# Will this change to a Trainium2 kernel pass its check?

The kernel runs 3 model parts in a row (loftr, citri, dsdec) on the 8 cores of one Trainium2 chip. It is written with Tile and Bass and kept as a source tree under src/, which a build step joins into one file. The check builds it, runs it in the instruction-level simulator with the race detector on, and compares the outputs with a reference. The source before the change passes.

## The change

~~~diff
--- a/src/dsdec/load.py
+++ b/src/dsdec/load.py
@@ -13,9 +13,9 @@
 def early(k):
     return by_heads(k, "w_uk") + whole(k, "w_kv", "dsdec_w_kv") + halves(k, "w_qd", "dsdec_w_q")
 def middle(k):
-    return by_heads(k, "w_uv") + halves(k, "w_gate", "dsdec_w_gate") + whole(k, "w_od", "dsdec_w_o")
+    return by_heads(k, "w_uv") + halves(k, "w_gate", "dsdec_w_gate")
 def late(k):
-    return halves(k, "w_upd", "dsdec_w_up")
+    return whole(k, "w_od", "dsdec_w_o") + halves(k, "w_upd", "dsdec_w_up")
 def last(k):
     down, at, out = k.ins["dsdec_w_down"][:, :].rearrange("(r x) n -> x r n", r=8), 0, []
     for m, size in enumerate(PIECES):
--- a/src/dsdec/run.py
+++ b/src/dsdec/run.py
@@ -3,7 +3,7 @@
 from src.common.names import ACT
 from src.common.sync import Section
 from src.dsdec import absorb, cache, context, ffn, fresh, merge, project, scores
-PIECES = range(12, 15)
+PIECES = range(10, 15)
 LATS = " ".join(f"lat{b}" for b in range(6))
 def turn_cache(k, name, numbers, engines=("act", "dve")):
     with Section(k, name, **cache.touched(numbers, engines)) as s:
@@ -16,14 +16,14 @@
         absorb.fill(k, s, *names)
 def query(k):
     with Section(k, "dsdec_query",
-                 pe="ones land_hsum parts w_sq mean16 squeezed w_ex sqT ident hT1 w_qd0 w_qd1 w_kv qn ukT qnT qr lat5 "
+                 pe="ones land_hsum parts w_sq mean16 squeezed w_ex sqT ident hT1 w_qd0 w_qd1 w_kv qn ukT qnT qr lat4 "
                     "b0 b1 b2 b3 b4 b5 b6 b7",
                  act="vecs2 squeezed gate xdT sqT qnT msg_q latT b1 b2 b5 b6",
                  dve="parts mean vecs2 mean16 gate gls y48 x48 xdT hT1 small qn kvs turns qc qs qr msg_q b0 b1 b3 b4 b7",
                  pool="small half") as s:
         last, gate = pool.run(k, s)
         s.early(last, "w_down0 w_down1 w_down2 w_down3")
-        cache.piece(k, s, 11, "act", bank=2)
+        cache.piece(k, s, 9, "act", bank=2)
         warm.spin(k, 3, bank=5)
         absorb.run(k, s, *project.run(k, s, finish.kept(k, s, gate)))
 def wait_for_queries(k):
--- a/src/loftr/norm_in.py
+++ b/src/loftr/norm_in.py
@@ -24,8 +24,7 @@
         affine = turn.affine_act if c > 1 else turn.affine_dve
         marks.append(affine(k, s, out[:, c, :], views[c // 2][:, c % 2, :], of(k, gain, c), of(k, bias, c)))
     return marks[1], marks[3]
-def run(k, s, *vectors):
-    a, b = normed(k, s, k["xa"][:, :], k["xb"][0:SIDE, :], k["xna"][:, :], k["xnb"][0:SIDE, :])
+def first(k, s, a, b, *vectors):
     wait(k.nc.scalar, *vectors)
     return turned(k, s, k["xna"], k["xnb"], k["hT"], "loftr_g_a", "loftr_b_a", (0, 1), a, b)
 
--- a/src/loftr/run.py
+++ b/src/loftr/run.py
@@ -4,6 +4,7 @@
 from src.common.sync import Section
 from src.dsdec import cache
 from src.loftr import attn_out, handover, keys, mix, mlp, norm_in, query, state
+from src.loftr.config import SIDE
 def front(k):
     with Section(k, "loftr_front",
                  pe="ones vec_rows tap_rows xna xnb hT ident pick bias w_k w_v ka kb vxa vxb b0 b1 b2 b3 b4 b5 b6 b7",
@@ -12,12 +13,14 @@
                  pool="stat_a stat_b half") as s:
         warm.prime(k, s, ACT.Exp)
         warm.spin(k, 8, bank=6)
+        normed = norm_in.normed(k, s, k["xa"][:, :], k["xb"][0:SIDE, :], k["xna"][:, :], k["xnb"][0:SIDE, :])
         early = vectors.turn(k, s, vectors.FIRST, "vec_rows", "vecs", 7)
-        warm.spin(k, 6, bank=6)
+        warm.spin(k, 5, bank=6)
+        keys.biases(k)
+        warm.spin(k, 7, bank=6)
+        ready = norm_in.first(k, s, *normed, early)
+        warm.spin(k, 2, bank=6)
         s.early(vectors.turn(k, s, vectors.TAPS, "tap_rows", "taps", 7, early), "taps")
-        keys.biases(k)
-        warm.spin(k, 4, bank=6)
-        ready = norm_in.run(k, s, early)
         warm.spin(k, 2, bank=6)
         keys.run(k, s, ready)
 def queries(k):
@@ -25,7 +28,7 @@
         query.run(k, s)
 def middle(k):
     with Section(k, "loftr_middle",
-                 pe="land_state ident sx qT mixa mixb mixT xa xb pick bias x2na x2nb h2T hidT xT_lo xT_hi un lat4 lat5 ones vec_rows2 "
+                 pe="land_state ident sx qT mixa mixb mixT xa xb pick bias x2na x2nb h2T hidT xT_lo xT_hi un lat3 lat4 ones vec_rows2 "
                     "b0 b1 b2 b3 b4 b5 b6 b7",
                  act="primed half sx mixT x2a x2b vecs h2T hidT xT_hi edges cstat un hTc vecs2 latT b0 b1 b2 b3 b4 b5 b6 b7",
                  dve="sx inv mixa mixb mixT stats statsb stat_a stat_b x2na x2nb vecs h2T x2a x2b ident taps diag_a xT_lo edges "
@@ -37,11 +40,10 @@
         def piece(*numbers, bank=None):
             for i in numbers:
                 pieces.append(cache.piece(k, s, i, "act", pieces[-1] if pieces else (), bank))
-        mixed = mix.run(k, s, state_in, lambda *read: (attn_out.start(k, *state_in, *read), piece(8), warm.spin(k, 2, bank=6)))
-        h2, x2 = attn_out.run(k, s, mixed, lambda: (warm.spin(k, 3, bank=6), piece(9), warm.spin(k, 3, bank=6)))
+        mixed = mix.run(k, s, state_in, lambda *read: (attn_out.start(k, *state_in, *read), piece(6), warm.spin(k, 2, bank=6)))
+        h2, x2 = attn_out.run(k, s, mixed, lambda: (warm.spin(k, 3, bank=6), piece(7), warm.spin(k, 3, bank=6)))
         hidden = mlp.up(k, s, h2)
-        taps.by_dve(k, s, 0)
-        diag = taps.by_dve(k, s, 1)
+        diag = taps.by_dve(k, s, 0)
         mlp.biases(k, x2)
         vectors.turn(k, s, vectors.SECOND, "vec_rows2", "vecs2", 3, hidden[3])
         y = {("a", 0): mlp.down(k, s, "a", 0, hidden), ("b", 0): mlp.down(k, s, "b", 0), ("a", 1): mlp.down(k, s, "a", 1)}
@@ -58,7 +60,7 @@
         last = conv.convolve(k, s, 3)
         s.early(last, "diag_b")
         warm.spin(k, 3, bank=4)
-        piece(10, bank=5)
+        piece(8, bank=5)
         warm.spin(k, 3, bank=4)
         conv.turned(k, s, *conv.normed(k, s, first, last))
         for mark in (turned, y["b", 1]):
--- a/src/schedule.py
+++ b/src/schedule.py
@@ -50,14 +50,15 @@
     loftr.front(k)
     taps.by_pool(k, 2)
     gather(k, 0, k["land_state"][:, :, :], k["part"][:, :])
-    taps.by_pool(k, 3)
+    for c in (3, 1):
+        taps.by_pool(k, c)
     k.stream.pause("land_state")
     up, down = loftr_load.weights(k, "w_mup", "w_mdown")
     lat = dsdec_load.cache(k)
     k.stream.run("stream_loftr2", [up, down, *lat[5:]])
     k.stream.run("stream_citri", citri_load.weights(k))
     loftr.queries(k)
-    dsdec.turn_cache(k, "cache_a", range(0, 8))
+    dsdec.turn_cache(k, "cache_a", range(0, 6))
     loftr.middle(k)
     rows_from_first(k, 2, k["x48"][:, :, :].rearrange("p c t -> p (c t)"), k["x48s"][:, :, :].rearrange("p c t -> p (c t)"))
     rows_to_first(k, 4, [(lambda r: k.rows0[r], k["y0a"][:, :]), (lambda r: k.tail0[r], k["y0b"][0:32, :])], [k.rows0, k.tail0])
@@ -68,8 +69,9 @@
     gather(k, 1, k["land_hsum"][:, :], k["msg_hsum"][:, :], "R p f -> S (R p) f")
     dsdec.fill(k, "hT1", "sqT", "msg_q", "q32", "p32")
     rows_from_first(k, 3, k["y48"][:, :, :].rearrange("p c t -> p (c t)"), k["y48s"][:, :, :].rearrange("p c t -> p (c t)"), last=True)
+    k.stream.run("stream_gate", dsdec_load.middle(k))
     k.stream.pause("y48")
-    k.stream.run("stream_middle", dsdec_load.middle(k) + dsdec_load.late(k))
+    k.stream.run("stream_up", dsdec_load.late(k))
 def last_layer(k):
     dsdec.turn_uk(k)
     dsdec.query(k)
~~~

## Review

How do src/dsdec/run.py's sections use pieces and what tiles do they declare?

~~~text
$ cat -n src/dsdec/run.py | sed -n '1,75p'
1	from src.citri import finish, pool
2	from src.common import warm
3	from src.common.names import ACT
4	from src.common.sync import Section
5	from src.dsdec import absorb, cache, context, ffn, fresh, merge, project, scores
6	PIECES = range(12, 15)
7	LATS = " ".join(f"lat{b}" for b in range(6))
8	def turn_cache(k, name, numbers, engines=("act", "dve")):
9	    with Section(k, name, **cache.touched(numbers, engines)) as s:
10	        cache.pieces(k, s, numbers, engines)
11	def turn_uk(k):
12	    with Section(k, "dsdec_uk", pe="w_uk ident b6 b7", act="ukT b7", dve="ukT b6") as s:
13	        cache.keys_up(k, s)
14	def fill(k, *names):
15	    with Section(k, "fill_" + names[0], pool=" ".join(names)) as s:
16	        absorb.fill(k, s, *names)
17	def query(k):
18	    with Section(k, "dsdec_query",
19	                 pe="ones land_hsum parts w_sq mean16 squeezed w_ex sqT ident hT1 w_qd0 w_qd1 w_kv qn ukT qnT qr lat5 "
20	                    "b0 b1 b2 b3 b4 b5 b6 b7",
21	                 act="vecs2 squeezed gate xdT sqT qnT msg_q latT b1 b2 b5 b6",
22	                 dve="parts mean vecs2 mean16 gate gls y48 x48 xdT hT1 small qn kvs turns qc qs qr msg_q b0 b1 b3 b4 b7",
23	                 pool="small half") as s:
24	        last, gate = pool.run(k, s)
25	        s.early(last, "w_down0 w_down1 w_down2 w_down3")
26	        cache.piece(k, s, 11, "act", bank=2)
27	        warm.spin(k, 3, bank=5)
28	        absorb.run(k, s, *project.run(k, s, finish.kept(k, s, gate)))
29	def wait_for_queries(k):
30	    lists = cache.touched(PIECES)
31	    with Section(k, "dsdec_wait", pe=lists["pe"] + " pick bias2 squeezed w_ex xsel b0 b1 b3",
32	                 act=lists["act"] + " primed half b0 b3", dve=lists["dve"] + " xdT xsel xs yb ls yls sig y0p b1") as s:
33	        gate = pool.rows(k, s)
34	        s.early(gate, "sig")
35	        warm.prime(k, s, ACT.Exp)
36	        merge.residual(k, s)
37	        s.early(finish.own(k, s, gate), "y1")
38	        cache.pieces(k, s, PIECES)
39	def score(k):
40	    with Section(k, "dsdec_score", pe="ones q32 qd latT rotT new newT rotn rotnT ident b0 b1 b2 b3",
41	                 act="land_q land_k junk q32 qd p small b2", pool="small half",
42	                 dve="land_q land_k q32 small turns kc ks rotn g_c new newT rotnT dots owner spread b1 b2 b3") as s:
43	        ready, dense = scores.operands(k, s)
44	        new = fresh.normed(k, s)
45	        warm.spin(k, 2, bank=0)
46	        scores.past(k, s, 0, ready[0])
47	        turned = fresh.turned(k, s, *new)
48	        past = scores.past(k, s, 1, ready[1])
49	        scores.softmax(k, s, past, scores.new(k, s, dense, turned))
50	        warm.spin(k, 6, bank=0)
51	def attend(k):
52	    with Section(k, "dsdec_context", pe=f"p spread spreadT p32 new ctx ident {LATS} b0 b4 b5 b6",
53	                 act="spreadT primed half b5", dve="p32 ctx small msg_c b0 b4 b6") as s:
54	        context.run(k, s)
55	        warm.prime(k, s, ACT.Silu)
56	def values(k):
57	    with Section(k, "dsdec_values", pe="ones land_c w_uv b1 b7", dve="mixTd b1") as s:
58	        warm.spin(k, 11)
59	        merge.values(k, s)
60	def out(k):
61	    with Section(k, "dsdec_out", pe="ones land_m w_od b2 b7", dve="xs x2s x2s16 b2") as s:
62	        warm.spin(k, 11)
63	        s.early(merge.project(k, s), "x2s16")
64	def ffn_up(k):
65	    with Section(k, "dsdec_up", pe="ones ident land_x h2Td w_gate0 w_gate1 w_upd0 w_upd1 fold small hidd b2 b3 b4 b5 b6 b7",
66	                 act="land_x junk small gated b5", pool="small half",
67	                 dve="vecs2 h2Td small gated hidd hidTd b2 b3 b4 b5 b6") as s:
68	        warm.spin(k, 11)
69	        ffn.up(k, s)
70	def ffn_down(k):
71	    with Section(k, "dsdec_down", pe="ones land_h w_downd b1 b7", dve="ys x2s b1") as s:
72	        warm.spin(k, 11)
73	        ffn.down(k, s)
~~~

The schedule calls dsdec.turn_cache and dsdec_load.cache. This look is to find which latent tile and bank each cache piece reads and writes, and which waits it makes, in the cache module imported by the dsdec sections.

~~~text
$ cat -n src/dsdec/cache.py | sed -n '1,60p'
1	from src.common import warm
2	from src.common.sync import wait
3	from src.dsdec.config import LATC, OWN_HEADS, PASTC, ROT, SEQS
4	BANK, SPIN = {"dve": 6, "act": 7}, 4
5	PIECES = [(b, c) for b in range(SEQS) for c in range(0, LATC, 2)] + [(b, LATC) for b in range(0, SEQS, 2)]
6	def piece(k, s, i, engine, last=(), bank=None):
7	    nc, (b, c) = k.nc, PIECES[i]
8	    rows = ROT if c == LATC else 128
9	    ps = k.bank16(bank or BANK[engine])[0:rows, :].rearrange("p (x s e) -> p x s e", x=2, s=PASTC)
10	    wait(nc.tensor, *last)
11	    for x in range(2):
12	        for n in range(PASTC):
13	            source = k["rot"][:, b + x, n, :] if c == LATC else k[f"lat{b}"][:, n, 128 * (c + x):128 * (c + x) + 128]
14	            m = nc.tensor.transpose(ps[:, x, n, :], source, k["ident"][:, :])
15	    m = s.pe(m)
16	    out = k["rotT"][:, b:b + 2, :] if c == LATC else k["latT"][:, b, c:c + 2, :]
17	    ps = ps.rearrange("p x s e -> p x (s e)")
18	    if engine == "act":
19	        wait(nc.scalar, m)
20	        return (s.act(nc.scalar.copy(out, ps)),)
21	    wait(nc.vector, m)
22	    return (s.dve(nc.vector.tensor_copy(out, ps)),)
23	def pieces(k, s, numbers, engines=("act", "dve")):
24	    last = dict.fromkeys(engines, ())
25	    for n, i in enumerate(numbers):
26	        engine = engines[n % len(engines)]
27	        last[engine] = piece(k, s, i, engine, last[engine])
28	        warm.spin(k, 2, bank=SPIN)
29	    return last
30	def touched(numbers, engines=("act", "dve")):
31	    out = {"pe": {"ident", "ones", f"b{SPIN}"}}
32	    for n, i in enumerate(numbers):
33	        (b, c), engine = PIECES[i], engines[n % len(engines)]
34	        out["pe"] |= {"rot" if c == LATC else f"lat{b}", f"b{BANK[engine]}"}
35	        out.setdefault(engine, set()).update({"rotT" if c == LATC else "latT", f"b{BANK[engine]}"})
36	    return {engine: " ".join(sorted(names)) for engine, names in out.items()}
37	def keys_up(k, s):
38	    nc, marks = k.nc, []
39	    for h in range(OWN_HEADS):
40	        ps = k.bank16(BANK["act"] - h)[:, 0:512]
41	        for c in range(LATC):
42	            m = nc.tensor.transpose(ps[:, 128 * c:128 * c + 128], k["w_uk"][:, c, h, :], k["ident"][:, :])
43	        marks.append(s.pe(m))
44	    wait(nc.scalar, marks[1])
45	    s.act(nc.scalar.copy(k["ukT"][:, 0, :], k.bank16(BANK["act"])[:, 0:512]))
46	    wait(nc.vector, marks[1])
47	    s.dve(nc.vector.tensor_copy(k["ukT"][:, 1, :], k.bank16(BANK["act"] - 1)[:, 0:512]))
~~~

Cache pieces 10 to 14 are enumerated by line 5 of src/dsdec/cache.py. The change reorders loftr_front and renumbers the cache pieces of loftr_middle. This look is to find the full source of both sections before the change and what stands ahead of each moved step.

~~~text
$ cat -n src/loftr/run.py | sed -n '1,80p'
1	from src.citri import conv, taps
2	from src.common import vectors, warm
3	from src.common.names import ACT
4	from src.common.sync import Section
5	from src.dsdec import cache
6	from src.loftr import attn_out, handover, keys, mix, mlp, norm_in, query, state
7	def front(k):
8	    with Section(k, "loftr_front",
9	                 pe="ones vec_rows tap_rows xna xnb hT ident pick bias w_k w_v ka kb vxa vxb b0 b1 b2 b3 b4 b5 b6 b7",
10	                 act="primed half hT vecs kma kea kmb keb vxa part b1 b4",
11	                 dve="xa xb stats statsb stat_a stat_b xna xnb vecs hT kma kmb kea keb ka kb vxb part b0 b2 b3 b5 b7",
12	                 pool="stat_a stat_b half") as s:
13	        warm.prime(k, s, ACT.Exp)
14	        warm.spin(k, 8, bank=6)
15	        early = vectors.turn(k, s, vectors.FIRST, "vec_rows", "vecs", 7)
16	        warm.spin(k, 6, bank=6)
17	        s.early(vectors.turn(k, s, vectors.TAPS, "tap_rows", "taps", 7, early), "taps")
18	        keys.biases(k)
19	        warm.spin(k, 4, bank=6)
20	        ready = norm_in.run(k, s, early)
21	        warm.spin(k, 2, bank=6)
22	        keys.run(k, s, ready)
23	def queries(k):
24	    with Section(k, "loftr_query", pe="hT w_q b2 b3", act="qm qe", dve="vecs b_q1 qm qe qT b2 b3") as s:
25	        query.run(k, s)
26	def middle(k):
27	    with Section(k, "loftr_middle",
28	                 pe="land_state ident sx qT mixa mixb mixT xa xb pick bias x2na x2nb h2T hidT xT_lo xT_hi un lat4 lat5 ones vec_rows2 "
29	                    "b0 b1 b2 b3 b4 b5 b6 b7",
30	                 act="primed half sx mixT x2a x2b vecs h2T hidT xT_hi edges cstat un hTc vecs2 latT b0 b1 b2 b3 b4 b5 b6 b7",
31	                 dve="sx inv mixa mixb mixT stats statsb stat_a stat_b x2na x2nb vecs h2T x2a x2b ident taps diag_a xT_lo edges "
32	                     "cstats cstat un hTc vecs2 b0 b1 b2 b3 b4 b5 b6 b7",
33	                 pool="stat_a stat_b cstat half xT_lo xT_hi x48s") as s:
34	        state_in = state.run(k, s)
35	        warm.prime(k, s, ACT.Gelu_apprx_tanh)
36	        pieces = []
37	        def piece(*numbers, bank=None):
38	            for i in numbers:
39	                pieces.append(cache.piece(k, s, i, "act", pieces[-1] if pieces else (), bank))
40	        mixed = mix.run(k, s, state_in, lambda *read: (attn_out.start(k, *state_in, *read), piece(8), warm.spin(k, 2, bank=6)))
41	        h2, x2 = attn_out.run(k, s, mixed, lambda: (warm.spin(k, 3, bank=6), piece(9), warm.spin(k, 3, bank=6)))
42	        hidden = mlp.up(k, s, h2)
43	        taps.by_dve(k, s, 0)
44	        diag = taps.by_dve(k, s, 1)
45	        mlp.biases(k, x2)
46	        vectors.turn(k, s, vectors.SECOND, "vec_rows2", "vecs2", 3, hidden[3])
47	        y = {("a", 0): mlp.down(k, s, "a", 0, hidden), ("b", 0): mlp.down(k, s, "b", 0), ("a", 1): mlp.down(k, s, "a", 1)}
48	        _, low = handover.run(k, s, 0, y["a", 0], y["b", 0])
49	        y["b", 1] = mlp.down(k, s, "b", 1)
50	        s.early(("pe", s.count["pe"]), "w_o w_mup w_mdown")
51	        conv.convolve(k, s, 0, low, diag)
52	        turned, high = handover.run(k, s, 1, y["a", 1], y["b", 1])
53	        for half, ready in enumerate((low, high)):
54	            handover.kept(k, s, half, ready)
55	        first = conv.convolve(k, s, 1)
56	        s.early(first, "diag_a")
57	        conv.convolve(k, s, 2, high)
58	        last = conv.convolve(k, s, 3)
59	        s.early(last, "diag_b")
60	        warm.spin(k, 3, bank=4)
61	        piece(10, bank=5)
62	        warm.spin(k, 3, bank=4)
63	        conv.turned(k, s, *conv.normed(k, s, first, last))
64	        for mark in (turned, y["b", 1]):
65	            s.early(mark, "y0a y0b")
~~~

The change splits norm_in.run into a call of normed and a function named first. This look is to find what normed and turned wait for, and which engines they use.

~~~text
$ cat -n src/loftr/norm_in.py | sed -n '1,40p'
1	from src.common import norms, turn
2	from src.common.sync import wait
3	from src.common.vectors import of
4	from src.loftr.config import EPS, ROWS, SIDE, TOKENS
5	def normed(k, s, xa, xb, outa, outb, ready_a=(), ready_b=()):
6	    root_a = norms.statistics(k, s, [xa], k["stats"], k["stat_a"][:, :], EPS, [ready_a])
7	    root_b = norms.statistics(k, s, [xb], k["statsb"][0:SIDE], k["stat_b"][0:SIDE, :], EPS, [ready_b])
8	    a = norms.centre(k, s, outa, xa, k["stat_a"], root_a)
9	    b = norms.centre(k, s, outb, xb, k["stat_b"][0:SIDE], root_b)
10	    return a, b
11	def turned(k, s, a, b, out, gain, bias, banks, ready_a, ready_b):
12	    nc, marks = k.nc, []
13	    views = [k.bank16(bank)[:, 0:2 * TOKENS].rearrange("p (c t) -> p c t", c=2) for bank in banks]
14	    wait(nc.tensor, ready_a)
15	    for c in range(4):
16	        nc.tensor.transpose(views[c // 2][:, c % 2, 0:ROWS], a[:, 128 * c:128 * c + 128], k["ident"][:, :])
17	    wait(nc.tensor, ready_b)
18	    for c in range(4):
19	        t = nc.tensor.transpose(views[c // 2][:, c % 2, ROWS:TOKENS], b[0:SIDE, 128 * c:128 * c + 128],
20	                                k["ident"][0:SIDE, 0:SIDE])
21	        if c % 2:
22	            wait(nc.scalar if c == 3 else nc.vector, s.pe(t))
23	    for c in range(4):
24	        affine = turn.affine_act if c > 1 else turn.affine_dve
25	        marks.append(affine(k, s, out[:, c, :], views[c // 2][:, c % 2, :], of(k, gain, c), of(k, bias, c)))
26	    return marks[1], marks[3]
27	def run(k, s, *vectors):
28	    a, b = normed(k, s, k["xa"][:, :], k["xb"][0:SIDE, :], k["xna"][:, :], k["xnb"][0:SIDE, :])
29	    wait(k.nc.scalar, *vectors)
30	    return turned(k, s, k["xna"], k["xnb"], k["hT"], "loftr_g_a", "loftr_b_a", (0, 1), a, b)
~~~

How does Section order tiles across sections, and what does s.early release?

~~~text
$ cat -n src/common/sync.py | sed -n '1,80p'
1	ENGINES = ("pe", "act", "dve", "pool")
2	def lines(tc):
3	    return {e: tc.alloc_semaphore(f"line_{e}") for e in ENGINES}
4	class Section:
5	    def __init__(self, k, name, **uses):
6	        self.k, self.uses, self.done = k, uses, {}
7	        self.count = dict.fromkeys(ENGINES, 0)
8	        self.guard = k.tc.tile_critical(name=name, done=self.done)
9	    def __enter__(self):
10	        self.guard.__enter__()
11	        return self
12	    def __exit__(self, *error):
13	        if error[0] is None:
14	            for e, names in self.uses.items():
15	                assert self.count[e], f"{e} has no mark"
16	                self.early((self.k.lines[e], self.count[e]), names)
17	            assert all(e in self.uses for e in ENGINES if self.count[e]), "an engine's tensors are not listed"
18	        return self.guard.__exit__(*error)
19	    def early(self, mark, names):
20	        mark = (self.k.lines.get(mark[0], mark[0]), mark[1]) if isinstance(mark[0], str) else mark
21	        self.done.setdefault(mark, []).extend(self.k[n][:] for n in names.split())
22	    def _mark(self, engine, inst):
23	        self.count[engine] += 1
24	        inst.then_inc(self.k.lines[engine], 1)
25	        return self.k.lines[engine], self.count[engine]
26	    def pe(self, inst):
27	        return self._mark("pe", inst)
28	    def act(self, inst):
29	        return self._mark("act", inst)
30	    def dve(self, inst):
31	        return self._mark("dve", inst)
32	    def pool(self, inst):
33	        return self._mark("pool", inst)
34	def wait(engine, *marks):
35	    for sem, count in marks:
36	        engine.wait_ge(sem, count)
~~~

The front section now turns taps after norm_in. This look is to find what vectors.turn writes, which bank and engine it uses, what its last argument waits for and what it returns.

~~~text
$ cat -n src/common/vectors.py | sed -n '1,80p'
1	from src.common.arena import Slot
2	from src.common.names import BF16, F32
3	from src.common.sync import wait
4	EARLY = {"loftr_g_a": 4, "loftr_b_a": 4, "loftr_b_q": 4, "loftr_g_m": 4, "loftr_b_m": 4, "loftr_b_mup": 8}
5	LATE = {"citri_g_a0": 8, "citri_b_a0": 8, "citri_b_up0": 16, "citri_b_down0": 8, "citri_b_sq0": 1, "citri_b_ex0": 8,
6	        "citri_ls0": 8, "dsdec_g_a": 16, "dsdec_g_m": 16, "spare": 1}
7	ROWS = EARLY | LATE
8	FIRST, SECOND = sum(EARLY.values()), sum(LATE.values())
9	TAPS = 11 * 8
10	BIAS = [("loftr_b_k", 0), ("loftr_b_v", 0), ("loftr_b_o", 0), ("loftr_b_mdown", 0), ("citri_b_down0", 0),
11	        ("citri_b_down0", 512), ("citri_b_ex0", 0), ("citri_b_ex0", 512)]
12	def slots():
13	    c = "const"
14	    return [
15	        Slot("vec_rows", (128, 128), BF16, c, 2816, "load", "keys"),
16	        Slot("vec_rows2", (128, 128), BF16, c, 256, "load", "mlp"),
17	        Slot("tap_rows", (128, 128), BF16, c, 3072, "load", "taps"),
18	        Slot("vecs", (128, FIRST), F32, c, 3328, "load", "end"),
19	        Slot("vecs2", (128, SECOND), F32, c, 3456, "load", "end"),
20	        Slot("taps", (128, TAPS), F32, c, 3840, "load", "mlp"),
21	        Slot("bias", (4, 512), BF16, c, 4256, "load", "mlp"),
22	        Slot("bias2", (4, 512), BF16, c, 1536, "load", "own_gate"),
23	    ]
24	def of(k, name, i=0, count=1):
25	    at = i
26	    for n, rows in ROWS.items():
27	        if n == name:
28	            break
29	        at += rows
30	    tile, at = ("vecs", at) if name in EARLY else ("vecs2", at - FIRST)
31	    return k[tile][:, at:at + count]
32	def add_bias(k, out, name, i=0, rows=128, cols=slice(0, 512)):
33	    r = BIAS.index((name, 512 * i))
34	    return k.nc.tensor.matmul(out, k["pick"][:, r % 4, 0:rows], k[table(r)][:, cols], start=True, stop=False)
35	def table(r):
36	    return "bias" if r < 4 else "bias2"
37	def rows(k, slot, names):
38	    out, at = [], 0
39	    for name in names:
40	        source = k.ins["citri_b_sq0" if name == "spare" else name][:].rearrange("(r c) -> r c", c=128)
41	        out.append((slot, k[slot][at:at + ROWS[name], :], source))
42	        at += ROWS[name]
43	    return out
44	def bias_rows(k, which):
45	    return [(table(r), k[table(r)][r % 4:r % 4 + 1, :], k.ins[BIAS[r][0]][BIAS[r][1]:BIAS[r][1] + 512].rearrange("(r c) -> r c", r=1))
46	            for r in which]
47	def taps(k):
48	    return [("tap_rows", k["tap_rows"][0:TAPS, :], k.ins["citri_taps0"][:, :].rearrange("j (c e) -> (j c) e", e=128))]
49	def turn(k, s, rows, source, out, bank, *ready):
50	    nc, turned = k.nc, k.bank16(bank)
51	    wait(nc.tensor, *ready)
52	    wait(nc.vector, s.pe(nc.tensor.transpose(turned[:, 0:rows], k[source][0:rows, :], k["ident"][0:rows, 0:rows])))
53	    return s.dve(nc.vector.tensor_copy(k[out][:, :], turned[:, 0:rows]))
~~~

In loftr_front, the DVE copy into vecs would now follow the centring instead of preceding it. How do the norms statistics and centre order one DVE instruction behind another?

~~~text
$ cat -n src/common/norms.py | sed -n '1,60p'
1	from src.common.names import ALU
2	from src.common.sync import wait
3	def statistics(k, s, pieces, stats, out, eps, ready=()):
4	    v, rows = k.nc.vector, out.shape[0]
5	    for i, piece in enumerate(pieces):
6	        wait(v, *(ready[i] if ready else ()))
7	        m = s.dve(v.bn_stats(stats[:, 6 * i:6 * i + 6], piece))
8	    wait(v, m)
9	    m = s.dve(v.bn_aggr(out, stats[:, 0:6 * len(pieces)]))
10	    wait(v, m)
11	    m = s.dve(v.tensor_scalar(out[:, 1:2], out[:, 1:2], eps, None, ALU.add))
12	    return root(k, s, out[:, 1:2], out[:, 1:2], k["half"][0:rows, 0:1], m)
13	def root(k, s, out, x, half, *ready):
14	    wait(k.nc.gpsimd, *ready)
15	    return s.pool(k.nc.gpsimd.tensor_tensor(out, x, half, ALU.pow))
16	def centre(k, s, out, x, stat, *ready):
17	    wait(k.nc.vector, *ready)
18	    return s.dve(k.nc.vector.tensor_scalar(out, x, stat[:, 0:1], stat[:, 1:2], ALU.subtract, ALU.mult))
~~~

src/common/norms.py lines 8 and 10 make DVE wait for its own marks between a write and a dependent read, so program order was not relied on there. Does turn.affine_dve make DVE wait before it reads vecs?

~~~text
$ cat -n src/common/turn.py | sed -n '1,40p'
1	from src.common.names import ACT, ALU
2	def affine_dve(k, s, out, x, gain, bias):
3	    return s.dve(k.nc.vector.tensor_scalar(out, x, gain, bias, ALU.mult, ALU.add))
4	def affine_act(k, s, out, x, gain, bias):
5	    return s.act(k.nc.scalar.activation(out, x, ACT.Identity, bias=bias, scale=gain))
~~~

src/common/turn.py line 3 makes no wait, and the DVE wait at src/loftr/norm_in.py line 22 is on a PE mark that follows the centring. This look is to find what the docs say of a DVE read behind a DVE write in program order.

~~~text
$ grep -rnE 'same engine|same-engine|read-after-write|RAW|in program order|earlier write|scalar operand.*(early|before)|pipelin.*DVE|DVE.*pipelin' docs/trainium-docs/engines
(library or docs, not printed)
~~~

docs/trainium-docs/engines/02-vector-engine.md lines 313 to 325 say that the drain after a DVE operation is no fence for a read behind a write. This look is to find which operand kinds are unsafe and what makes the order safe.

~~~text
$ cat -n docs/trainium-docs/engines/02-vector-engine.md | sed -n '318,366p'
(library or docs, not printed)
~~~

Line 325 of 02-vector-engine.md reports stale reads measured on trn2 under relaxed ordering, where one DVE operation directly follows another without a semaphore: where a reduced statistic serves the next operation as its scalar operand, and where the second operation copies the end of the tile that the first one wrote. A semaphore, another DVE operation in between or strict ordering cures them. The query section writes b_q1, qm and qT on DVE, and src/loftr/run.py line 24 lists them. Does src/loftr/query.py wait for its own DVE marks before reading what DVE wrote?

~~~text
$ cat -n src/loftr/query.py | sed -n '1,40p'
1	from src.common.names import ACT, ALU
2	from src.common.sync import wait
3	from src.common.vectors import of
4	from src.loftr.config import CHUNKS, TOKENS
5	def run(k, s):
6	    nc = k.nc
7	    v = nc.vector
8	    plus = s.dve(v.tensor_scalar(k["b_q1"][:, :], of(k, "loftr_b_q", 0, 4), 1.0, None, ALU.add))
9	    out = [k.bank(b)[:, 0:2 * TOKENS].rearrange("p (c t) -> p c t", c=2) for b in (2, 3)]
10	    done, expd = {}, {}
11	    for i in range(CHUNKS):
12	        for j in range(CHUNKS):
13	            m = nc.tensor.matmul(out[i // 2][:, i % 2, :], k["w_q"][:, j, 128 * i:128 * i + 128], k["hT"][:, j, :], start=j == 0,
14	                                 stop=j == CHUNKS - 1, skip_group_check=True)
15	        if i % 2:
16	            done[i // 2] = s.pe(m)
17	    for half in range(2):
18	        wait(v, done[half])
19	        for i in (2 * half, 2 * half + 1):
20	            m = s.dve(v.tensor_scalar(k["qm"][:, i, :], out[half][:, i % 2, :], of(k, "loftr_b_q", i), 0.0, ALU.add, ALU.min))
21	        wait(nc.scalar, m)
22	        part = slice(2 * half, 2 * half + 2)
23	        expd[half] = s.act(nc.scalar.activation(k["qe"][:, part, :], k["qm"][:, part, :], ACT.Exp))
24	    wait(v, plus)
25	    for half in range(2):
26	        wait(v, expd[half])
27	        for i in (2 * half, 2 * half + 1):
28	            s.dve(v.scalar_tensor_tensor(k["qT"][:, i, :], out[half][:, i % 2, :], k["b_q1"][:, i:i + 1], k["qe"][:, i, :],
29	                                         ALU.add, ALU.max))
~~~

src/loftr/query.py line 24 makes DVE wait for its own mark plus before line 28 reads b_q1. The early mark in norm_in goes to nc.scalar. The spins in loftr_front are regrouped around the tap turn. This look is to find which engine warm.spin and warm.prime use, and whether either one makes a wait or a mark that could cover the vecs copy.

~~~text
$ grep -rnE . src/common/warm.py
1:from src.common.names import F32
2:def spin(k, count, bank=7):
3:    one = k["ones"][:, 0:1]
4:    for _ in range(count):
5:        k.nc.tensor.matmul(k.bank(bank), one.to_broadcast([128, 128]), one.to_broadcast([128, 512]), start=True, stop=True)
6:def prime(k, s, func):
7:    assert k["half"].dtype == F32
8:    return s.act(k.nc.scalar.activation(k["primed"][:, :], k["half"][:, :], func))
~~~

src/common/warm.py showed that spin and prime make no wait. Does the changed kernel report a race between the DVE copy into vecs and affine_dve?

## Verdict

1. In loftr_front, the change puts normed ahead of the turn of vec_rows and the turn of taps behind norm_in.
2. Before, the DVE copy into vecs (vectors.py 53) preceded the centring (norms.py 18). PE waited for the centring marks, and DVE waited for PE (norm_in.py 14, 17, 22), so the copy was proved complete before affine_dve read vecs.
3. Now the copy follows both centrings. PE's transposes wait for earlier DVE counts, first() gives the early mark to nc.scalar alone, and the tap turn's PE wait on early comes later. spin makes no wait (warm.py), nor does affine_dve (turn.py 3).
4. The vector-engine page, line 325, reports stale reads in two measured cases of two DVE operations in a row without a semaphore (trn2, relaxed ordering), and affine_dve comes next on DVE after the copy; norms.py 8 and 10 and query.py 24 wait for DVE's own marks. This weighs most. The detector's rule for one engine was not read, so its report is likely, not proven.
5. The renumbered cache pieces match the declared tiles: 6 and 7 read lat3, 8 and 9 read lat4, and from 10 on touched lists lat5 or rot (cache.py 5, 34).

Forecast: data race.

## The check

~~~text
tile_stack_loftr_citri_dsdec.py: 47 modules, 1689 lines
E   concourse.bass_interp.WorkerRaceCondition: Worker process crashed during simulation: 1 (exit code 1), 2 (exit code 1), 3 (exit code 1), 4 (exit code 1), 5 (exit code 1), 6 (exit code 1), 7 (exit code 1), 8 (exit code 1)
E   Worker 1 raised bass_rust.RaceCondition: Single-core race (core 0)
E   READ(timed_kernel/vecs_106) without proper synchronization with prior op WRITE(timed_kernel/vecs_106) which is DVE instruction #11, but this READ is only synchronized with DVE instructions through #10.
E   Prior Instruction I-390 : DVE TensorCopy wait:S[line_pe]>=1 out=[dt.float32@timed_kernel/vecs_106_set:[[28, 128], [1, 28]]] in=[dt.bfloat16@bank7_set:[[1024, 128], [1, 28]]]  update:S[line_dve]++1 layer=timed_kernel
E   Current Instruction I-420 : DVE TensorScalarPtr wait:S[line_pe]>=2 out=[dt.bfloat16@timed_kernel/hT_115_set:[[680, 128], [1, 170]]] in=[dt.bfloat16@bank0_set:[[1024, 128], [1, 170]], dt.float32@timed_kernel/vecs_106_set:[[28, 128], [1, 1]], dt.float32@timed_kernel/vecs_106_set+4:[[28, 128], [1, 1]]] op0=AluOpType.mult reverse0=False op1=AluOpType.add reverse1=False apply_transpose=False is_tensor_scalar_addr=False is_scalar_tensor_tensor=False is_tensor_tensor_scan=False negate_second_output=False  update:S[line_dve]++1 layer=timed_kernel
E   Prior WRITE AP: PhysicalAccessPattern(ap=[[28, 128], [1, 28]], offset=0, dtype=dt.float32, dynamic_ap_info=None, memref='timed_kernel/vecs_106', memsetref='timed_kernel/vecs_106_set', shape_register=None, bass_ap=None)
E   Current READ AP: PhysicalAccessPattern(ap=[[28, 128], [1, 1]], offset=0, dtype=dt.float32, dynamic_ap_info=None, memref='timed_kernel/vecs_106', memsetref='timed_kernel/vecs_106_set', shape_register=None, bass_ap=None)
E   Shadow view of prior WRITE:58
E   Shadow view of current READ:78
E   Prior Instruction Traceback:
E     File "test_sim_stack_loftr_citri_dsdec.py", line 1161, in test_tile_stack_loftr_citri_dsdec
E       _rtest()
E     File "test_sim_stack_loftr_citri_dsdec.py", line 867, in test_tile_stack_loftr_citri_dsdec
E       _ret = tile_stack_loftr_citri_dsdec_kernel(tc, ins, outs)
E     File "src/main.py:18, in tile_stack_loftr_citri_dsdec_kernel
E       schedule__run(common_kernel__Kernel(tc, ins, outs, schedule__slots(), schedule__ORDER))
E     File "src/schedule.py:44, in schedule__run
E       schedule__first_layers(k)
E     File "src/schedule.py:50, in schedule__first_layers
E       loftr_run__front(k)
E     File "src/loftr/run.py:17, in loftr_run__front
E       early = common_vectors__turn(k, s, common_vectors__FIRST, "vec_rows", "vecs", 7)
E     File "src/common/vectors.py:53, in common_vectors__turn
E       return s.dve(nc.vector.tensor_copy(k[out][:, :], turned[:, 0:rows]))
E   Current Instruction Traceback:
E     File "test_sim_stack_loftr_citri_dsdec.py", line 1161, in test_tile_stack_loftr_citri_dsdec
E       _rtest()
E     File "test_sim_stack_loftr_citri_dsdec.py", line 867, in test_tile_stack_loftr_citri_dsdec
E       _ret = tile_stack_loftr_citri_dsdec_kernel(tc, ins, outs)
E     File "src/main.py:18, in tile_stack_loftr_citri_dsdec_kernel
E       schedule__run(common_kernel__Kernel(tc, ins, outs, schedule__slots(), schedule__ORDER))
E     File "src/schedule.py:44, in schedule__run
E       schedule__first_layers(k)
E     File "src/schedule.py:50, in schedule__first_layers
E       loftr_run__front(k)
E     File "src/loftr/run.py:21, in loftr_run__front
E       ready = loftr_norm_in__first(k, s, *normed, early)
E     File "src/loftr/norm_in.py:29, in loftr_norm_in__first
E       return loftr_norm_in__turned(k, s, k["xna"], k["xnb"], k["hT"], "loftr_g_a", "loftr_b_a", (0, 1), a, b)
E     File "src/loftr/norm_in.py:25, in loftr_norm_in__turned
...
E     File "src/common/turn.py:3, in common_turn__affine_dve
E       return s.dve(k.nc.vector.tensor_scalar(out, x, gain, bias, common_names__ALU.mult, common_names__ALU.add))
E   caused by RuntimeError: in instruction I-420: OpDebugInfo(OpDebugInfoData { op_name: None, tensorizer_id: None, filename: Some("tile_stack_loftr_citri_dsdec.py"), lineno: Some(1180), bass_funcname: Some("common_turn__affine_dve"), kernel_name: Some("test_tile_stack_loftr_citri_dsdec:timed_kernel"), 
E   (The other workers' errors are in this exception's `raised`, and on stderr.)
1 failed
~~~

## Finding the cause

The check reported a RaceCondition on vecs between the DVE copy at src/common/vectors.py line 53 and the DVE affine at src/common/turn.py line 3, so for this pair the order of issue on DVE alone did not satisfy the detector. With the early mark also awaited by DVE in norm_in.first, does the changed kernel pass, or does a second fault of the change show?

The message names vecs: the DVE TensorCopy I-390 (src/common/vectors.py line 53) writes it as DVE instruction 11, and I-420 (src/common/turn.py line 3, called from norm_in.py line 25) reads it while synchronized with DVE only through 10. The change issues normed before the turn of vec_rows in src/loftr/run.py. The transposes at norm_in.py wait for the centring marks, which now precede the copy, so the wait for line_pe at 2 proves the centring and not the copy. Before, the copy preceded the centring, so that wait covered it. The move of normed ahead of the turn and that of the tap turn behind first set it off together: first hands the early mark to nc.scalar alone, and the tap turn, whose PE wait covers early, comes later.

~~~diff
--- a/src/loftr/norm_in.py
+++ b/src/loftr/norm_in.py
@@ -26,5 +26,6 @@
     return marks[1], marks[3]
 def first(k, s, a, b, *vectors):
     wait(k.nc.scalar, *vectors)
+    wait(k.nc.vector, *vectors)
     return turned(k, s, k["xna"], k["xnb"], k["hT"], "loftr_g_a", "loftr_b_a", (0, 1), a, b)
 
~~~

The race on vecs should go away, because DVE waits for its own copy before affine_dve reads the gains and biases. The copy precedes that wait on DVE, so the wait cannot block for ever. The check likely passes; the early tap 1 on the bytes of diag_a is the remaining doubt.

~~~text
tile_stack_loftr_citri_dsdec.py: 47 modules, 1690 lines
Relative error of output 0 in the simulator: 2.714e-03
Relative error of output 1 in the simulator: 3.326e-03
Relative error of output 2 in the simulator: 4.614e-03
1 passed
~~~

## Why

The change makes src/loftr/run.py call normed before the turn of vec_rows, so the DVE copy into vecs (src/common/vectors.py line 53) follows both centrings. The PE transposes in src/loftr/norm_in.py wait for the centring marks, first gives the copy's mark to nc.scalar alone, and the tap turn, whose PE wait covers it, now comes later. The check raised RaceCondition: affine_dve read vecs, written by DVE instruction 11, while synchronized with DVE only through 10. One added wait on nc.vector in first let the check pass, which isolates the missing wait; the two moves were not tried apart. In these runs affine_dve's read of vecs in loftr_front held where a wait, direct or through PE, reached a line_dve mark no earlier than the copy's, and failed where it reached only an earlier one.

Read before the verdict: src/dsdec/run.py:1-75, src/dsdec/cache.py:1-60, src/loftr/run.py:1-80, src/loftr/norm_in.py:1-40, src/common/sync.py:1-80, src/common/vectors.py:1-80, src/common/norms.py:1-60, src/common/turn.py:1-40, docs/trainium-docs/engines/02-vector-engine.md:318-366, src/loftr/query.py:1-40.
